# Will this change to a Trainium2 kernel pass its check?

The kernel runs 3 model parts in a row (sdxl, openelm, qwen317) on the 8 cores of one Trainium2 chip. It is written with Tile and Bass and kept as a source tree under src/, which a build step joins into one file. The check builds it, runs it in the instruction-level simulator with the race detector on, and compares the outputs with a reference. The source before the change passes.

## The change

~~~diff
--- a/src/common/stream.py
+++ b/src/common/stream.py
@@ -5,7 +5,7 @@
     return [(out[:, m], src[:, m]) for m in range(src.shape[1])]
 RUNS = dict.fromkeys([
     "s_wcq01", "s_wcq11", "s_wup0", "s_wup1", "s_wdown0", "o_wo0", "o_wo1", "o_wo2", "o_wgate0", "o_wgate1", "o_wup1",
-    "o_wdown0", "q_wgate1", "q_wgate2", "q_wgate3", "q_wgate4", "q_wup0", "q_wup1", "q_wup2",
+    "o_wdown0", "q_wgate1", "q_wgate2", "q_wgate3", "q_wgate4",
 ], 800)
 class Stream:
     def __init__(self, k, loads, depth=12):
--- a/src/qwen317/ffn.py
+++ b/src/qwen317/ffn.py
@@ -1,6 +1,7 @@
 from src.common import pipeline
 from src.common.core import ACT, P
 from src.common.linear import chain
+from src.common.order import warm
 from src.qwen317 import config as cfg
 from src.qwen317.inputs import residual
 def weight(k, which, n, cols):
@@ -37,6 +38,7 @@
     return banks
 def finish(k, n, ps):
     rows, got, y = half(n), k.tile("q_part_all"), k.tile("q_y_all")
+    warm(k, 1, cols=64)
     chain(k.nc, ps, ((k.ident[rows, rows], got[rows, r, :]) for r in range(8)), first=False)
     k.nc.vector.tensor_copy(y[rows, 0, :], ps)
     k.exchange.to_first(("q_y_all", "q_y_all:1")[n], rows=rows)
--- a/src/schedule.py
+++ b/src/schedule.py
@@ -146,7 +146,6 @@
     o_ffn.store(k, 1, "a", behind=[*k.exchange.waits, *k.stream.sections])
     at(k, "q_out")
     for n in range(2):
-        warm(k, 3)
         q_ffn.finish(k, n, y2[n])
         q_ffn.store(k, n)
 def run_all(tc, ins, outs):
~~~

## Review

The change edits RUNS in src/common/stream.py, finish in src/qwen317/ffn.py and the tail of src/schedule.py. What does src/common/stream.py do with a name that is in RUNS, and what with a name that is not?

~~~text
$ cat -n src/common/stream.py | sed -n '1,80p'
1	from src.common.order import after
2	def by_block(out, src):
3	    if len(src.shape) < 3 or src.ap[1][0] == src.shape[-1]:
4	        return [(out, src)]
5	    return [(out[:, m], src[:, m]) for m in range(src.shape[1])]
6	RUNS = dict.fromkeys([
7	    "s_wcq01", "s_wcq11", "s_wup0", "s_wup1", "s_wdown0", "o_wo0", "o_wo1", "o_wo2", "o_wgate0", "o_wgate1", "o_wup1",
8	    "o_wdown0", "q_wgate1", "q_wgate2", "q_wgate3", "q_wgate4", "q_wup0", "q_wup1", "q_wup2",
9	], 800)
10	class Stream:
11	    def __init__(self, k, loads, depth=12):
12	        self.k, self.todo, self.count, self.gates = k, list(loads), 0, []
13	        self.sections = []
14	        self.sems = [k.tc.alloc_semaphore(f"stream{n}") for n in range(depth)]
15	    def gate(self, gates):
16	        self.gates = gates
17	    def start(self):
18	        name, parts = self.todo.pop(0)
19	        tile = self.k.tile(name)
20	        self.section(name, [tile], [piece for part, src in parts for piece in by_block(part(tile), src)], RUNS.get(name))
21	    def small(self, name, loads):
22	        self.section(name, [*{tile.tensor.name: tile for tile, _, _ in loads}.values()], [load[1:] for load in loads])
23	    def section(self, name, tiles, copies, run=None):
24	        k, kw, sem = self.k, {'max_dma_last_dim': run} if run else {}, self.sems[self.count % len(self.sems)]
25	        self.count += 1
26	        with k.tc.tile_critical(name=f"load_{name}", done={(sem, 16 * len(copies)): tiles}) as section:
27	            for out, src in copies:
28	                k.nc.sync.dma_start(out=out, in_=src, **kw).then_inc(sem, 16)
29	        self.sections = [*self.sections[1 - len(self.sems) :], section]
30	        for inst in self.gates[0] if self.gates else ():
31	            after(k.tc, section, inst.ins, "the stream pauses for an exchange")
32	        self.gates = self.gates[-1:]
33	    def pump(self, until=None):
34	        k = self.k
35	        while self.todo and k.arena.regions[self.todo[0][0]].load <= k.arena.now:
36	            name = self.todo[0][0]
37	            self.start()
38	            if name == until:
39	                break
~~~

A name in RUNS adds max_dma_last_dim 800 to each dma_start of its load in Stream.section (lines 24 to 28); a name outside it passes no such keyword, and the semaphore target is 16 times len(copies) either way. What does warm in src/common/order.py write, read and order?

~~~text
$ cat -n src/common/order.py | sed -n '1,80p'
1	from concourse import mybir
2	P = 128
3	class Filler:
4	    def __init__(self):
5	        self.queue = []
6	    def add(self, work):
7	        self.queue.append(work)
8	    def take(self, units):
9	        while units > 0 and self.queue:
10	            try:
11	                next(self.queue[0])
12	                units -= 1
13	            except StopIteration:
14	                self.queue.pop(0)
15	    def drain(self):
16	        self.take(10**6)
17	def warm(k, count, cols=512, ps=None):
18	    ps = k.bank("warm", [P, 512]) if ps is None else ps
19	    for _ in range(count):
20	        k.nc.tensor.matmul(ps[:, 0:cols], k.ident[:], k.zeros[:, 0:cols], start=True, stop=True)
21	def after(tc, later, earlier, reason):
22	    info = mybir.DependencyInfo(mybir.DependencyClass.Sync, mybir.DependencyReason.DATA)
23	    tc.add_manual_dep(later, earlier.name, info, reason=reason)
~~~

warm takes k.bank("warm") unless it is given a ps, and issues start=True matmuls of k.ident and k.zeros into columns 0 to cols (src/common/order.py lines 17 to 20). What does src/qwen317/ffn.py read, write and order in finish?

~~~text
$ cat -n src/qwen317/ffn.py | sed -n '1,70p'
1	from src.common import pipeline
2	from src.common.core import ACT, P
3	from src.common.linear import chain
4	from src.qwen317 import config as cfg
5	from src.qwen317.inputs import residual
6	def weight(k, which, n, cols):
7	    j, m = (n % 4, n // 4) if n < 12 else (4, n - 12) if n < 15 else (5, 0)
8	    return k.tile(f"q_w{('gate', 'up')[which]}{j}")[:, m, cols]
9	TURNS = [[0, 4, 8], [1, 5, 9], [2, 6, 10], [3, 7, 11], [12, 13, 14, 15]]
10	def run(k, between):
11	    hT, hid = k.tile("q_hT_all"), k.tile("q_hid")
12	    rhs = lambda n: hT[:, :, 16 * n : 16 * n + 16]
13	    acts = [k.tile(f"q_act{n}") for n in range(6)]
14	    tiles = lambda name: [k.tile(f"q_w{name}{j}") for j in range(6)]
15	    first = (hid, P, cfg.KT, rhs, lambda i, n, cols: weight(k, i, n, cols), cfg.MTS, ACT.Silu, acts)
16	    pipeline.gates(k, "mm", [k.whole("q_hT_all"), *tiles("gate")], first, TURNS)
17	    parts, downs = [], [[k.tile(f"q_wdown{n}{mt}") for mt in range(6)] for n in range(2)]
18	    for n in range(2):
19	        part = k.tile(f"q_part{n}")
20	        down = lambda c, mt, n=n: downs[n][mt][:, 512 * c : 512 * c + 512]
21	        parts.append((part, ([part[:, c, :] for c in range(2)], lambda mt: hid[:, mt, :], down, len(cfg.MTS), 512)))
22	    pipeline.ups(k, "mm", [k.whole("q_hT_all"), hid, *tiles("up"), *downs[0]], first, TURNS, parts[:1], 2)
23	    k.nc.gpsimd.tensor_copy(k.tile("q_loaded")[0:1, :], hT[0:1, 0, 0:1])
24	    send_part(k, 0)
25	    between()
26	    pipeline.products(k, "mm", [hid, *downs[1]], parts[1][0], *parts[1][1], 2)
27	    send_part(k, 1)
28	def half(n):
29	    return slice(64 * n, 64 * n + 64)
30	def send_part(k, n):
31	    src = k.tile(f"q_part{n}")[:].rearrange("p c n -> p (c n)").rearrange("p (j n) -> p j n", n=cfg.PIECE)
32	    k.exchange.scatter(("q_part_all", "q_part_all:1")[n], src, "R (S q) j c -> S (j q) R c", dst=k.tile("q_part_all")[half(n)])
33	def begin(k):
34	    banks = [k.bank("wide", [P, cfg.PIECE])[half(n)] for n in range(2)]
35	    for n, ps in enumerate(banks):
36	        residual(k, ps, half(n))
37	    return banks
38	def finish(k, n, ps):
39	    rows, got, y = half(n), k.tile("q_part_all"), k.tile("q_y_all")
40	    chain(k.nc, ps, ((k.ident[rows, rows], got[rows, r, :]) for r in range(8)), first=False)
41	    k.nc.vector.tensor_copy(y[rows, 0, :], ps)
42	    k.exchange.to_first(("q_y_all", "q_y_all:1")[n], rows=rows)
43	def store(k, n):
44	    every, rows = k.tile("q_y_all"), k.outs[2].rearrange("(s q) n -> q s n", s=8)
45	    for j in range(4 * n, 4 * n + 4):
46	        k.store(rows[:, :, j * cfg.PIECE : (j + 1) * cfg.PIECE], every[16 * j : 16 * j + 16, :, :], "sa"[j % 2])
~~~

q_ffn.finish now fetches q_part_all and q_y_all before warm. q_ffn.begin takes two halves of wide banks. What stands around the removed warm call at the end of src/schedule.py, and when is y2 made?

~~~text
$ cat -n src/schedule.py | sed -n '85,160p'
85	    warm(k, 4)
86	    ffn.critical(k, "mm")
87	    resume(k, "s_red1")
88	    k.arena.set_banks(tr=(0, 1), mm=(2, 3, 6), bg=(4, 5), wide=(6, 3), acc=(7,), stat=(7,), warm=(7,))
89	    k.filler.add(ffn.background(k, 0, "bg"))
90	    k.filler.take(4)
91	    warm(k, 1)
92	    ffn.reduce(k, 1, y1)
93	    ffn.send_out(k, 1)
94	def openelm(k):
95	    k.arena.now = AT["o_in"]
96	    o_load.pad(k)
97	    k.stream.pump()
98	    ffn.store(k, 1)
99	    k.nc.gpsimd.memset(k.tile("o_V")[:, :, :, 64:65], 1.0)
100	    o_inputs.run(k)
101	    at(k, "o_qkv")
102	    o_qkv.run(k)
103	    at(k, "o_kv")
104	    o_qkv.share_kv(k)
105	    resume(k, "o_attn", early=True)
106	    o_attn.attend(k)
107	    at(k, "o_wo")
108	    o_attn.project(k)
109	    k.filler.drain()
110	    k.nc.gpsimd.memset(k.tile("s_y_all0")[:, 0, 0:1], 0.0)
111	    k.nc.gpsimd.tensor_copy(k.tile("mark")[0:1], k.tile("o_h2T_all0")[0:1, 0, 0:1])
112	    for half in range(2):
113	        ffn.send_part(k, 0, half)
114	    issued = k.nc.gpsimd.memset(k.tile("mark")[:], 0.0)
115	    resume(k, "o_ffn0", behind=issued)
116	    k.exchange.settle(2)
117	    o_ffn.critical(k, 0, "mm")
118	    k.stream.gate(k.exchange.gates())
119	    k.exchange.settle(3)
120	    ffn.reduce(k, 0)
121	    ffn.send_out(k, 0)
122	    k.filler.add(o_ffn.background(k, 1, "bg"))
123	    k.filler.take(5)
124	    y1 = o_ffn.begin(k, 0, "wide")
125	    at(k, "o_red0")
126	    o_ffn.total(k, 0, y1)
127	    at(k, "q_in")
128	    q_inputs.run(k, y1)
129	    issued = k.nc.gpsimd.memset(k.tile("mark")[:], 0.0)
130	    k.stream.gate([[issued], [issued]])
131	    k.exchange.gates()
132	    k.exchange.settle()
133	    k.filler.drain()
134	    o_ffn.send_parts(k, 1)
135	def qwen(k):
136	    at(k, "q_ffn")
137	    k.arena.set_banks(tr=(0, 1), mm=(2, 3, 6, 7), bg=(4, 5), wide=(0, 1), warm=(4,))
138	    ffn.store(k, 0)
139	    q_ffn.run(k, lambda: k.exchange.to_first("o_y_all0", k.tile("o_y0")[0:64]))
140	    y2 = q_ffn.begin(k)
141	    y1 = o_ffn.begin(k, 1, "bg")
142	    o_ffn.total(k, 1, y1)
143	    k.nc.vector.tensor_copy(k.tile("o_y1")[0:64], y1)
144	    k.exchange.to_first("o_y_all1", k.tile("o_y1")[0:64])
145	    o_ffn.store(k, 0, "s")
146	    o_ffn.store(k, 1, "a", behind=[*k.exchange.waits, *k.stream.sections])
147	    at(k, "q_out")
148	    for n in range(2):
149	        warm(k, 3)
150	        q_ffn.finish(k, n, y2[n])
151	        q_ffn.store(k, n)
152	def run_all(tc, ins, outs):
153	    k = Core(tc, ins, outs)
154	    with tc.sbuf_pool(name="arena", bufs=1) as sbuf, tc.psum_pool(name="banks", bufs=1) as psum, tc.manual_schedule():
155	        k.arena = Arena(sbuf, psum, REGIONS + o_plan.REGIONS + q_plan.REGIONS, USES + o_plan.USES + q_plan.USES)
156	        loads = {**load.weights(k), **o_load.weights(k), **q_load.weights(k)}
157	        k.stream = Stream(k, [(name, loads[name]) for name in LOADS])
158	        k.exchange, k.filler, k.sems = Exchange(k), Filler(), Sems(k)
159	        sdxl(k)
160	        openelm(k)
~~~

warm maps to bank 4 at line 137 of src/schedule.py. Where in src/ are bank, tile, zeros and the warm bank list defined?

~~~text
$ grep -rnE 'def (bank|tile|whole|set_banks|at|resume|store)\b|zeros|ident\b.*=|warm' src
src/sdxl/selfattn.py:3:from src.common.order import warm
src/sdxl/selfattn.py:10:        warm(k, 1, ps=banks[0])
src/sdxl/selfattn.py:56:    warm(k, 6)
src/sdxl/crossattn.py:2:from src.common.order import warm
src/sdxl/crossattn.py:45:    warm(k, 7)
src/sdxl/crossattn.py:47:    warm(k, 3)
src/sdxl/crossattn.py:51:    warm(k, 3)
src/sdxl/plan.py:10:    region("zeros", [512], BF16, "start", "end"),
src/sdxl/ffn.py:5:from src.common.order import warm
src/sdxl/ffn.py:11:    layer_norm_pair(k, halves(h3), halves(x2), cfg.EPS, "s_ln3", lambda: warm(k, 3), lambda: warm(k, 6))
src/sdxl/ffn.py:66:def store(k, par, engines="s"):
src/sdxl/ln1.py:3:from src.common.order import warm
src/sdxl/ln1.py:22:        warm(k, 1, cols=256)
src/sdxl/oproj.py:4:from src.common.order import warm
src/sdxl/oproj.py:20:    layer_norm_pair(k, halves(h2), outs, cfg.EPS, "s_ln2", lambda: (turn(k, "vectors5"), warm(k, 1)), lambda: warm(k, 6), True)
src/qwen317/inputs.py:16:    rows = k.ident[0:64, 0:64].rearrange("p (q j) -> p j q", j=4)
src/qwen317/ffn.py:40:    chain(k.nc, ps, ((k.ident[rows, rows], got[rows, r, :]) for r in range(8)), first=False)
src/qwen317/ffn.py:43:def store(k, n):
src/schedule.py:5:from src.common.order import Filler, warm
src/schedule.py:29:def at(k, stage):
src/schedule.py:32:def resume(k, stage, early=False, behind=None):
src/schedule.py:48:    k.arena.set_banks(tr=(0, 1, 6, 7), warm=(5,))
src/schedule.py:50:    warm(k, 20)
src/schedule.py:54:    k.arena.set_banks(tr=(0, 1), mm=(2, 3, 4, 5), acc=(6, 7), stat=(7,), row=(2, 3, 4, 5), wide_row=(2, 4), warm=(6,))
src/schedule.py:64:    warm(k, 5)
src/schedule.py:77:    k.arena.set_banks(tr=(0, 1), mm=(4, 5, 2, 3), wide=(6,), stat=(7,), warm=(7,))
src/schedule.py:85:    warm(k, 4)
src/schedule.py:88:    k.arena.set_banks(tr=(0, 1), mm=(2, 3, 6), bg=(4, 5), wide=(6, 3), acc=(7,), stat=(7,), warm=(7,))
src/schedule.py:91:    warm(k, 1)
src/schedule.py:137:    k.arena.set_banks(tr=(0, 1), mm=(2, 3, 6, 7), bg=(4, 5), wide=(0, 1), warm=(4,))
src/schedule.py:149:        warm(k, 3)
src/common/arena.py:61:    def tile(self, name):
src/common/arena.py:64:    def set_banks(self, **groups):
src/common/arena.py:66:    def bank(self, group, shape, dtype=mybir.dt.float32):
src/common/core.py:13:    def tile(self, name):
src/common/core.py:21:    def whole(self, name):
src/common/core.py:24:    def bank(self, group, shape, dtype=F32):
src/common/core.py:28:    def store(self, out, in_, engine="s", behind=()):
src/common/order.py:17:def warm(k, count, cols=512, ps=None):
src/common/order.py:18:    ps = k.bank("warm", [P, 512]) if ps is None else ps
(53 lines in all)
~~~

src/qwen317/ffn.py lines 11 to 27 use q_wup tiles as matmul inputs after the stream loads them. Where do the q_wup and q_part_all and q_y_all names appear in src/, with their places, sizes and spans?

~~~text
$ grep -rnE 'q_wup|q_w\{|q_part|q_y_all|q_wdown|wup' src
src/qwen317/plan.py:8:    *[region(f"q_w{n}{j}", [3 if j < 5 else 1, 768], BF16, START[n][j], "q_ffn", LOAD.get((n, j))) for n in ("gate", "up") for j in range(6)],
src/qwen317/plan.py:9:    *[region(f"q_wdown{n}{m}", [1024], BF16, ("q_in", "q_ffn")[n], "q_ffn", "q_ffn") for n in range(2) for m in range(6)],
src/qwen317/plan.py:18:    *[region(f"q_part{n}", [2, 512], BF16, "q_ffn", "end") for n in range(2)],
src/qwen317/plan.py:22:    use("q_part_all", "x_a", [8, 256], "q_in", "q_out"),
src/qwen317/plan.py:23:    use("q_y_all", "x_c", [8, 256], "q_out", "end"),
src/qwen317/ffn.py:8:    return k.tile(f"q_w{('gate', 'up')[which]}{j}")[:, m, cols]
src/qwen317/ffn.py:14:    tiles = lambda name: [k.tile(f"q_w{name}{j}") for j in range(6)]
src/qwen317/ffn.py:17:    parts, downs = [], [[k.tile(f"q_wdown{n}{mt}") for mt in range(6)] for n in range(2)]
src/qwen317/ffn.py:19:        part = k.tile(f"q_part{n}")
src/qwen317/ffn.py:31:    src = k.tile(f"q_part{n}")[:].rearrange("p c n -> p (c n)").rearrange("p (j n) -> p j n", n=cfg.PIECE)
src/qwen317/ffn.py:32:    k.exchange.scatter(("q_part_all", "q_part_all:1")[n], src, "R (S q) j c -> S (j q) R c", dst=k.tile("q_part_all")[half(n)])
src/qwen317/ffn.py:39:    rows, got, y = half(n), k.tile("q_part_all"), k.tile("q_y_all")
src/qwen317/ffn.py:42:    k.exchange.to_first(("q_y_all", "q_y_all:1")[n], rows=rows)
src/qwen317/ffn.py:44:    every, rows = k.tile("q_y_all"), k.outs[2].rearrange("(s q) n -> q s n", s=8)
src/qwen317/load.py:6:            out[f"q_w{name}{j}"] = [(whole, blocked(w(name)[384 * j : 384 * (j + 1), :], 3))]
src/qwen317/load.py:7:        out[f"q_w{name}5"] = [(lambda t: t[:, 0, :], w(name)[1920:2048, :])]
src/qwen317/load.py:10:            out[f"q_wdown{n}{m}"] = [(whole, w("down")[128 * m : 128 * (m + 1), 1024 * n : 1024 * (n + 1)])]
src/schedule.py:27:    *[f"q_wgate{j}" for j in range(6)], *[f"q_wup{j}" for j in range(6)], *[f"q_wdown{n}{m}" for n in range(2) for m in range(6)],
src/common/stream.py:7:    "s_wcq01", "s_wcq11", "s_wup0", "s_wup1", "s_wdown0", "o_wo0", "o_wo1", "o_wo2", "o_wgate0", "o_wgate1", "o_wup1",
src/common/stream.py:8:    "o_wdown0", "q_wgate1", "q_wgate2", "q_wgate3", "q_wgate4", "q_wup0", "q_wup1", "q_wup2",
src/common/exchange.py:5:PIECES = {"s_op_all": 2, "s_part_all1": 2, "s_part_all0": 2, "q_part_all": 2, "q_y_all": 2}
src/openelm/plan.py:21:    *[region(f"o_wup{c}", [2, 3, 448], BF16, "o_kv", "q_ffn", "o_attn") for c in range(2)],
~~~

q_part_all is a piece of x_a from q_in to q_out and q_y_all a piece of x_c from q_out to end (src/qwen317/plan.py lines 22 and 23). tile and bank live in src/common/arena.py (lines 61 to 66) and src/common/core.py (lines 13 to 28). How does the arena create a tile or bank?

~~~text
$ cat -n src/common/arena.py | sed -n '1,80p'
1	from concourse import mybir
2	from src.common.stages import ORDER
3	SBUF_BYTES = 191 * 1024
4	BANKS = 8
5	BANK_BYTES = 2048
6	SIZES = {mybir.dt.float32: 4, mybir.dt.bfloat16: 2}
7	class Region:
8	    def __init__(self, name, shape, dtype, first, last, load=None):
9	        self.name, self.shape, self.dtype, self.first, self.last, self.offset = name, shape, dtype, first, last, None
10	        self.load = first if load is None else load
11	        size = SIZES[dtype]
12	        for n in shape[1:]:
13	            size *= n
14	        self.bytes = -(-size // 32) * 32
15	    def meets(self, other):
16	        return self.first <= other.last and other.first <= self.last
17	class Use:
18	    def __init__(self, name, buffer, shape, first, last, at=0):
19	        self.name, self.buffer, self.shape, self.first, self.last, self.at, self.size = name, buffer, shape, first, last, at, 1
20	        for n in shape:
21	            self.size *= n
22	    def view(self, tile):
23	        dims = "abcd"[: len(self.shape)]
24	        sizes = dict(zip(dims, self.shape))
25	        return tile[:, self.at : self.at + self.size].rearrange(f"p ({' '.join(dims)}) -> p {' '.join(dims)}", **sizes)
26	    def meets(self, other):
27	        apart = self.at >= other.at + other.size or other.at >= self.at + self.size
28	        return self.buffer == other.buffer and not apart and self.first <= other.last and other.first <= self.last
29	WEIGHTS = [(1, 1), (1, 0.5), (0.5, 0.5), (2, 1), (1, 2), (0, 1), (1, 0), (0.25, 0.5), (0.5, 1)]
30	def pack(regions, capacity=SBUF_BYTES):
31	    for n, (a, b) in enumerate(WEIGHTS):
32	        try:
33	            return place(sorted(regions, key=lambda r: -(r.bytes**a) * (r.last - r.first + 1) ** b), capacity)
34	        except MemoryError as e:
35	            if n == len(WEIGHTS) - 1:
36	                raise e
37	def place(regions, capacity):
38	    placed = []
39	    for r in regions:
40	        busy = sorted((o.offset, o.offset + o.bytes) for o in placed if o.meets(r))
41	        at = 0
42	        for lo, hi in busy:
43	            if at + r.bytes <= lo:
44	                break
45	            at = max(at, hi)
46	        if at + r.bytes > capacity:
47	            raise MemoryError(f"no room for {r.name} ({r.bytes} bytes, stages {r.first} to {r.last}) at {at}")
48	        r.offset = at
49	        placed.append(r)
50	    return {r.name: r for r in regions}
51	class Arena:
52	    def __init__(self, sbuf, psum, regions, uses):
53	        self.sbuf, self.psum, self.regions, self.now, self.serial = sbuf, psum, pack(regions), 0, 0
54	        self.banks, self.turn, self.uses = {}, {}, {u.name: u for u in uses}
55	        for u in uses:
56	            for other in uses:
57	                assert u is other or not u.meets(other), f"{u.name} and {other.name} meet in {u.buffer}"
58	    def check(self, name):
59	        r = self.uses[name] if name in self.uses else self.regions[name]
60	        assert r.first <= self.now <= r.last, f"{name} is planned for {ORDER[r.first]} to {ORDER[r.last]}, not {ORDER[self.now]}"
61	    def tile(self, name):
62	        r = self.regions[name]
63	        return self.sbuf.tile(list(r.shape), r.dtype, name=name, offset=r.offset)
64	    def set_banks(self, **groups):
65	        self.banks, self.turn = groups, dict.fromkeys(groups, 0)
66	    def bank(self, group, shape, dtype=mybir.dt.float32):
67	        choice = self.banks[group]
68	        first = choice[self.turn[group] % len(choice)]
69	        self.turn[group] += 1
70	        self.serial += 1
71	        return self.psum.tile(list(shape), dtype, name=f"{group}_{self.serial}", offset=first * BANK_BYTES)
~~~

warm still stands directly before the chain in program order with one bank call, and arena.tile and bank issue nothing but an sbuf or psum tile at a set offset. Hazards: (a) the DMA shape or its semaphore count, (b) bank 4 against y1. For hazard (a), the grep pointed to src/qwen317/load.py lines 6 and 7 for the q_wup sources; line 6 builds its own with blocked. Which sources and dimensions do the q_wup0 to q_wup2 loads have, and do q_wup3 and q_wup4, outside RUNS before and after, have the same?

~~~text
$ cat -n src/qwen317/load.py | sed -n '1,40p'
1	from src.sdxl.load import blocked
2	def weights(k):
3	    w, whole, out = (lambda name: k.ins[f"qwen317_w_{name}"]), (lambda t: t[:]), {}
4	    for name in ("gate", "up"):
5	        for j in range(5):
6	            out[f"q_w{name}{j}"] = [(whole, blocked(w(name)[384 * j : 384 * (j + 1), :], 3))]
7	        out[f"q_w{name}5"] = [(lambda t: t[:, 0, :], w(name)[1920:2048, :])]
8	    for n in range(2):
9	        for m in range(6):
10	            out[f"q_wdown{n}{m}"] = [(whole, w("down")[128 * m : 128 * (m + 1), 1024 * n : 1024 * (n + 1)])]
11	    return out
~~~

q_wup0 to q_wup4 have one form of source in src/qwen317/load.py lines 5 and 6. For hazard (b), y1 comes from o_ffn.begin(k, 1, "bg") at line 141 of src/schedule.py, and bg is banks 4 and 5 while warm is bank 4. Which bank and rows does o_ffn.begin take, and who last reads it?

~~~text
$ cat -n src/openelm/ffn.py | sed -n '1,80p'
1	from src.common import mlp, pipeline
2	from src.common.core import ACT, P
3	from src.common.linear import chain
4	from src.openelm import config as cfg
5	def parts(k, half):
6	    hT, hid, part = k.tile(f"o_h2T_all{half}"), k.tile(f"o_hid{half}"), k.tile(f"o_part{half}")
7	    rhs = lambda n: hT[:, :, 16 * n : 16 * n + 16]
8	    weight = lambda i, n, cols: k.tile(f"o_w{('gate', 'up')[i]}{n % 4 // 2}")[:, n % 2, n // 4, cols]
9	    down = lambda c, mt: k.tile(f"o_wdown{mt // 2}")[:, mt % 2, cfg.PIECE * c : cfg.PIECE * (c + 1)]
10	    acts = [k.tile(f"o_act{n}") for n in range(4)]
11	    first = (hid, P, cfg.KT, rhs, weight, cfg.MTS, ACT.Silu, acts)
12	    return first, ([part[:, j, :] for j in range(4)], lambda mt: hid[:, mt, :], down, 4, cfg.PIECE)
13	def critical(k, half, banks):
14	    first, second = parts(k, half)
15	    reads = [k.whole(n) for n in (f"o_h2T_all{half}", f"o_hid{half}", *(f"o_w{n}{j}" for n in ("gate", "up", "down") for j in range(2)))]
16	    pipeline.mlp(k, banks, reads, first[0], first[7], [first], [(k.tile(f"o_part{half}"), 0, second)])
17	    send_parts(k, half)
18	def background(k, half, banks):
19	    first, second = parts(k, half)
20	    yield from mlp.hidden(k, banks, *first)
21	    yield from mlp.down(k, banks, *second)
22	def send_parts(k, half):
23	    part = k.tile(f"o_part{half}")
24	    k.exchange.scatter(f"o_part_all{half}", part[:], "R (S q) j c -> S (q j) R c", dst=k.tile(f"o_part_all{half}")[0:64, :, :], critical=half == 0)
25	def begin(k, half, group):
26	    ps = k.bank(group, [P, cfg.PIECE])[0:64]
27	    k.nc.tensor.matmul(ps, k.tile("o_pick")[:, half, :], k.tile("o_x1")[:], start=True, stop=False)
28	    return ps
29	def total(k, half, ps):
30	    got = k.tile(f"o_part_all{half}")
31	    chain(k.nc, ps, ((k.ident[0:64, 0:64], got[0:64, r, :]) for r in range(8)), first=False)
32	def store(k, half, engine="s", behind=()):
33	    rows = k.outs[1].rearrange("(h s q) (j c) -> h (q j) s c", h=2, s=8, j=4)
34	    k.store(rows[half], k.tile(f"o_y_all{half}")[0:64], engine, behind)
~~~

y1 takes the first bg bank with 64 rows, and line 143 of src/schedule.py has the vector engine copy it. For (a), src/qwen317/load.py imports blocked from src/sdxl/load.py. Does blocked give contiguous runs of one row or of three rows per partition?

~~~text
$ cat -n src/sdxl/load.py | sed -n '1,40p'
1	from concourse import bass
2	from src.common.consts import copy
3	from src.common.core import P
4	from src.sdxl import config as cfg
5	def x_tiles(k):
6	    nc, x = k.nc, k.ins["sdxl_x"]
7	    for t in range(2):
8	        nc.sync.dma_start(out=k.tile(f"s_xt{t}")[:], in_=x[bass.ds(k.pid % 2 * cfg.HALF + t * P, P), :])
9	def own_rows(k):
10	    x, own = k.ins["sdxl_x"], k.tile("s_xown")
11	    return [copy(k, own[32 * h : 32 * h + 32, :], x[bass.ds(k.pool_pid * 32 + h * cfg.HALF, 32), :], k.nc.gpsimd) for h in range(2)]
12	def columns(k):
13	    for n, name in enumerate(["g_a", "b_a"]):
14	        k.nc.scalar.dma_start(out=k.tile("s_cols")[:, n, :], in_=k.ins[f"sdxl_{name}"].rearrange("(p k) -> p k", p=P))
15	def blocked(ap, m):
16	    return ap.rearrange("(p m) n -> p m n", m=m)
17	def tiled(ap):
18	    return ap.rearrange("(m p) n -> p m n", p=P)
19	def pad(k):
20	    k.nc.vector.memset(k.tile("s_wo")[0:64, 2, :], 0.0)
21	def weights(k):
22	    w = lambda name: k.ins[f"sdxl_w_{name}"]
23	    whole = lambda t: t[:]
24	    out = {f"s_w{n}": [(whole, blocked(w(n), 10))] for n in ("q", "k", "v")}
25	    out["s_mem"] = [(whole, k.ins["sdxl_mem"][:, :])]
26	    out["s_wckv"] = [(lambda t, n=n: t[:, n, :, :], blocked(w(name), 16)) for n, name in enumerate(("ck", "cv"))]
27	    out["s_wo"] = [(lambda t: t[:, 0:2, :], tiled(w("o")[0:256, :])), (lambda t: t[64:128, 2, :], w("o")[256:320, :])]
28	    for j in range(2):
29	        rows = slice(j * cfg.SPLIT, (j + 1) * cfg.SPLIT)
30	        for name in ("gate", "up"):
31	            out[f"s_w{name}{j}"] = [(whole, blocked(w(name)[rows, :], 5))]
32	        for name in ("cq", "co"):
33	            for part, ms in enumerate((slice(0, 2), slice(2, 5))):
34	                out[f"s_w{name}{j}{part}"] = [(whole, blocked(w(name)[rows, :], 5)[:, ms, :])]
35	    for n, rows in enumerate((slice(0, 384), slice(384, 640))):
36	        out[f"s_wdown{n}"] = [(whole, tiled(w("down")[rows, :]))]
37	    return out
~~~

blocked keeps m at a stride of one row, so by_block yields one copy per q_wup tile and the target stays 16. For (b), the psum tiles lie at set offsets. What do the docs on Tile say about tiles with an offset?

~~~text
$ grep -rnE 'done=|tile_critical|offset=' docs
(library or docs, not printed)
~~~

For (b), docs/trainium-docs/programming-models/02-tile.md line 48 is the rule on tiles with offsets, which may overlap and still get waits. Does a first write to a new tile wait for users of earlier tiles on the same bytes?

~~~text
$ cat -n docs/trainium-docs/programming-models/02-tile.md | sed -n '44,92p'
(library or docs, not printed)
~~~

A first write to an offset tile waits for the last use of earlier tiles on its bytes. The chain in q_ffn.finish has first=False, and its accumulation stays in wide banks 0 and 1, apart from warm in bank 4. The default run limit in Bass itself was not read. Does the changed kernel pass the check?

## Verdict

1. The change drops max_dma_last_dim 800 from the q_wup0, q_wup1 and q_wup2 loads, and replaces three 512-column warm matmuls by one of 64 columns inside q_ffn.finish, before its chain.
2. DMA shape and count: blocked keeps a row stride of 768, so by_block gives one copy and section's target stays 16. q_wup3 and q_wup4 have the same form of source and region and are outside RUNS already. Closed, except that the default limit was seen only through those loads.
3. Bank 4: warm is bank 4, and y1 takes the first bg bank, also 4, copied by the vector engine at line 143 of src/schedule.py. A first write to an offset tile waits for the last use of earlier tiles on its bytes. Closed.
4. Accumulation: y2 lies in wide banks 0 and 1; the chain has first=False, and warm's start touches bank 4. Closed.
5. Order: warm remains ahead of the chain; arena.tile and bank issue nothing but a tile at a set offset. Closed.
6. The weightiest risk is the longer DMA run, which likely alters time, not data.

Forecast: passes.

## The check

~~~text
tile_stack_sdxl_openelm_qwen317.py: 37 modules, 1717 lines
Relative error of output 0 in the simulator: 5.028e-03
Relative error of output 1 in the simulator: 6.243e-03
Relative error of output 2 in the simulator: 7.350e-03
1 passed
~~~

## What the pass rests on

The check printed 1 passed, with relative errors of 5.028e-03, 6.243e-03 and 7.350e-03, so the changed kernel passes. The warm matmul now stands inside q_ffn.finish, while y2 from q_ffn.begin is still open in wide banks 0 and 1. What does the check say when line 137 of src/schedule.py gives warm bank 0 instead of 4?

Line 137 of src/schedule.py keeps warm in bank 4, apart from wide banks 0 and 1, where q_ffn.begin has left y2 half summed for the chain in q_ffn.finish. With warm in bank 0, its first write must wait for the last use of the y2 tile there, by the rule on tiles with offsets. That use, the chain and the vector tensor_copy, is issued after warm, and the chain follows warm on the tensor engine. The wait then likely closes a cycle, and Tile's scheduler should refuse the kernel at the build.

~~~diff
--- a/src/schedule.py
+++ b/src/schedule.py
@@ -134,7 +134,7 @@
     o_ffn.send_parts(k, 1)
 def qwen(k):
     at(k, "q_ffn")
-    k.arena.set_banks(tr=(0, 1), mm=(2, 3, 6, 7), bg=(4, 5), wide=(0, 1), warm=(4,))
+    k.arena.set_banks(tr=(0, 1), mm=(2, 3, 6, 7), bg=(4, 5), wide=(0, 1), warm=(0,))
     ffn.store(k, 0)
     q_ffn.run(k, lambda: k.exchange.to_first("o_y_all0", k.tile("o_y0")[0:64]))
     y2 = q_ffn.begin(k)
~~~

Deadlock at the build is likely: Tile's scheduler should report a tile slot in bank 0, with the first warm matmul of q_ffn.finish waiting for the release of the first wide tile, whose chain comes later; no simulation should run.

~~~text
tile_stack_sdxl_openelm_qwen317.py: 37 modules, 1717 lines
E   concourse.bass_interp.DeadlockException: Deadlock detected!
E   Tile warm_178_3708 (needed by I-3709, InstMatmult from src/common/order.py:20) is waiting for a slot of tag 'offset=0 bytes=2048 bufs=1 align_bytes=32' of pool 'banks' (bufs=1); all of that tag's slots are held by wide_175_3539.
E   If the tiles on a line above must be live at the same time, raise bufs= for their tag or give some of them another tag.
E   If tiles on the same bytes must be live at the same time, give one of them other bytes, for example with offset= or a larger ring window.
Core 0 deadlocked waiting for tile slot warm_178_3708 (space=PSUM, bytes=262144, tag=Some("offset=0 bytes=2048 bufs=1 align_bytes=32_banks_98")) in I-3709
(cores stuck: [0]; every core's waits and its program are in check.log)
1 failed
~~~

## Why

In src/qwen317/ffn.py, warm now stands inside finish, ahead of the chain that completes y2. Line 137 of src/schedule.py gives warm bank 4, where y1 is copied out at line 143, before finish is called, while y2 stays half summed in wide banks 0 and 1. The changed kernel passed. With only warm's bank changed to 0, Tile's scheduler refused the build: warm_178_3708 waited for a slot held by wide_175_3539, whose chain and copy are issued after warm in finish. That run bears out the bank choice; no run isolates the RUNS edit, the smaller warm or its move into finish. In these runs, warm issued between begin and chain held in bank 4, where y1 had its last use issued before warm, and failed in bank 0, where the wide tile's last use came after it.

Read before the verdict: src/common/stream.py:1-80, src/common/order.py:1-80, src/qwen317/ffn.py:1-70, src/schedule.py:85-160, src/common/arena.py:1-80, src/qwen317/load.py:1-40, src/openelm/ffn.py:1-80, src/sdxl/load.py:1-40, docs/trainium-docs/programming-models/02-tile.md:44-92.
